# Will this change to a Trainium2 kernel pass its check?

The kernel runs 3 model parts in a row (dcn, ernie, nllbd) on the 8 cores of one Trainium2 chip. It is written with Tile and Bass and kept as a source tree under src/, which a build step joins into one file. The check builds it, runs it in the instruction-level simulator with the race detector on, and compares the outputs with a reference. The source before the change passes.

## The change

~~~diff
--- a/src/common/consts.py
+++ b/src/common/consts.py
@@ -23,6 +23,7 @@
     ident, ones, masks, swap = (kit.sb(n) for n in ("ident", "ones", "masks", "swap"))
     nc.gpsimd.memset(ones[:], 1.0)
     nc.gpsimd.memset(kit.sb("power")[:], -0.5)
+    nc.gpsimd.memset(kit.sb("fence")[:], 1.0)
     nc.gpsimd.affine_select(out=ident[:], in_=ones[:], pattern=[[-1, P]], compare_op=ALU.is_equal, fill=0.0, base=0, channel_multiplier=1)
     nc.gpsimd.memset(kit.sb("ones32")[:], 1.0)
     nc.gpsimd.tensor_copy(out=kit.sb("ident32")[:], in_=ident[:])
--- a/src/common/pipeline.py
+++ b/src/common/pipeline.py
@@ -12,7 +12,7 @@
         self.kit, self.total = kit, 0
         self.filled, self.emptied = (kit.tc.alloc_semaphore(name) for name in ("filled", "emptied"))
         self.steps = Steps(kit, "steps", kit.nc.vector)
-    def run(self, name: str, engine, fills, empty, tensors: list) -> None:
+    def run(self, name: str, engine, fills, empty, tensors: list, pieces: list = ()) -> None:
         done: dict = {}
         with self.kit.tc.tile_critical(name=name, done=done):
             count = 0
@@ -22,5 +22,7 @@
                 last.then_inc(self.filled, 1)
                 engine.wait_ge(self.filled, self.total)
                 empty(count - 1).then_inc(self.emptied, 1)
-            done[(self.emptied, count)] = tensors
+            for i, piece in enumerate(pieces[: count - 1]):
+                done[(self.emptied, i + 1)] = [piece]
+            done[(self.emptied, count)] = [*tensors, *pieces[count - 1 :]]
 
--- a/src/dcn/cross.py
+++ b/src/dcn/cross.py
@@ -3,16 +3,19 @@
 from src.dcn.plan import KO
 def sources(kit, layer: int) -> list:
     return [kit.sb("dcn.xT")] if layer == 0 else [kit.sb("dcn.x1T"), kit.sb("dcn.x1T.other")]
+def weights(kit, layer: int) -> list:
+    return [kit.sb(f"dcn.c0.{i}") for i in range(KO)] if layer == 0 else [kit.sb("dcn.c1.0")]
 def products(kit, layer: int) -> list:
-    weight, tiles = kit.sb(f"dcn.c{layer}.0"), sources(kit, layer)
+    tiles, ws = sources(kit, layer), weights(kit, layer)
     rhs = [tile[:, :, k, :] for tile in tiles for k in range(2 * KO // len(tiles))]
-    return [(lambda n, k=k: weight[:, k, n * P : (n + 1) * P], rhs[k]) for k in range(2 * KO)]
+    per = 2 * KO // len(ws)
+    return [(lambda n, k=k: ws[k // per][:, k % per, n * P : (n + 1) * P], rhs[k]) for k in range(2 * KO)]
 def start(kit, ring) -> list:
     tiles = banks(ring, KO)
     begin(kit, tiles, products(kit, 0), who=slice(0, 1))
     return tiles
 def run(kit, layer: int, tiles: list) -> None:
-    nc, weight = kit.nc, kit.sb(f"dcn.c{layer}.0")
+    nc = kit.nc
     first, out = kit.sb("dcn.firstT"), kit.sb(f"dcn.x{layer + 1}T")
     prev = first if layer == 0 else kit.sb("dcn.x1T")
     parts = [kit.sb("dcn.part", i) for i in range(len(tiles))]
@@ -28,7 +31,7 @@
             steps.need(products[j])
             last = nc.vector.tensor_tensor(out=out[:, :, n, :], in0=parts[i][:, j], in1=prev[:, :, n, :], op=ALU.add)
         return last
-    touched = [weight, *sources(kit, layer), first, out, kit.sb("dcn.cols"), *tiles, *parts]
+    touched = [*weights(kit, layer), *sources(kit, layer), first, out, kit.sb("dcn.cols"), *tiles, *parts]
     filling = fills(kit, tiles, products(kit, layer), starts=layer > 0, who=slice(None) if layer else slice(1, 2))
     kit.pipeline.run(f"dcn_c{layer}", nc.vector, filling, empty, unique(touched))
     if layer == 0:
--- a/src/dcn/deep.py
+++ b/src/dcn/deep.py
@@ -3,15 +3,14 @@
 from src.dcn.config import WHO
 from src.dcn.pairs import banks, begin, crossed, fills
 from src.dcn.plan import KH, KO
-def _relu(kit, name: str, tiles: list, filling, out, bias: str, sources: list) -> None:
+def _relu(kit, name: str, tiles: list, filling, outs: list, bias: str, sources: list) -> None:
     def empty(i: int):
         for j in range(2):
-            n = 2 * i + j
-            last = kit.nc.scalar.activation(out=out[:, :, n, :], in_=tiles[i][:, j], func=ACT.Relu, bias=kit.vec.col(bias, n), scale=1.0)
+            last = kit.nc.scalar.activation(out=outs[i][:, :, j, :], in_=tiles[i][:, j], func=ACT.Relu, bias=kit.vec.col(bias, 2 * i + j), scale=1.0)
         return last
-    kit.pipeline.run(name, kit.nc.scalar, filling, empty, [*sources, out, kit.sb("dcn.cols"), *tiles])
+    kit.pipeline.run(name, kit.nc.scalar, filling, empty, [*sources, kit.sb("dcn.cols"), *tiles], outs)
 def first(kit, ring) -> None:
-    xT, out = kit.sb("dcn.xT"), kit.sb("dcn.h1T")
+    xT, outs = kit.sb("dcn.xT"), [kit.sb(f"dcn.h1T.{i}") for i in range(KH // 2)]
     weights = [kit.sb(f"dcn.d1.{half}") for half in range(2)]
     tiles = banks(ring, KH)
     def filling():
@@ -19,35 +18,38 @@
             w, n0 = weights[i // 2], 2 * (i % 2)
             terms = [(lambda n, k=k: w[:, k, (n0 + n) * P : (n0 + n + 1) * P], xT[:, :, k, :]) for k in range(KD)]
             yield from fills(kit, [tile], terms)
-    _relu(kit, "dcn_d1", tiles, filling(), out, "dcn_b_d1", [xT, *weights])
-    kit.net.swap_pairs("dcn.h1T.other", crossed(out))
-def _second(kit, part: int) -> list:
-    w, hidden = kit.sb(f"dcn.d2.{part}"), kit.sb(("dcn.h1T", "dcn.h1T.other")[part])
-    return [(lambda n, k=k: w[:, k, n * P : (n + 1) * P], hidden[:, :, k, :]) for k in range(KH)]
+    _relu(kit, "dcn_d1", tiles, filling(), outs, "dcn_b_d1", [xT, *weights])
+    for half in range(2):
+        pieces = [crossed(outs[2 * half + i], slice(2 * i, 2 * i + 2)) for i in range(2)]
+        kit.net.swap_pairs(f"dcn.h1T.other.{half}", [piece for both in pieces for piece in both])
+def _second(kit, part: int, blocks=range(KH)) -> list:
+    w = kit.sb(f"dcn.d2.{part}")
+    hidden = lambda k: kit.sb(f"dcn.h1T.{k // 2}")[:, :, k % 2] if part == 0 else kit.sb(f"dcn.h1T.other.{k // 4}")[:, :, k % 4]
+    return [(lambda n, k=k: w[:, k, n * P : (n + 1) * P], hidden(k)) for k in blocks]
 def start_second(kit, ring) -> list:
     tiles = banks(ring, KO)
     begin(kit, tiles, _second(kit, 0))
     return tiles
 def second(kit, tiles: list) -> None:
-    touched = [kit.sb("dcn.h1T.other"), kit.sb("dcn.d2.1")]
-    _relu(kit, "dcn_d2", tiles, fills(kit, tiles, _second(kit, 1), starts=False), kit.sb("dcn.h2T"), "dcn_b_d2", touched)
+    half = KH // 2
+    begin(kit, tiles, _second(kit, 1, range(half)), starts=False)
+    outs = [kit.sb(f"dcn.h2T.{i}") for i in range(KO // 2)]
+    filling = fills(kit, tiles, _second(kit, 1, range(half, KH)), starts=False, by_bank=True)
+    _relu(kit, "dcn_d2", tiles, filling, outs, "dcn_b_d2", [kit.sb("dcn.h1T.other.1"), kit.sb("dcn.d2.1")])
 def last(kit, ring) -> list:
-    nc, h2T, out = kit.nc, kit.sb("dcn.h2T"), kit.sb("dcn.sum.out")
-    own = []
-    for who in reversed(range(WHO)):
-        for half in range(2):
-            cols = slice(half * HALF, (half + 1) * HALF)
-            ps = ring.next((P, HALF), F32)
-            pairs = [(h2T[:, who, k, :], kit.sb(f"dcn.d3.{half}")[:, k, :]) for k in range(KO)]
-            if who:
-                accumulate(nc, ps[:], pairs)
-                copy = nc.vector.tensor_copy if half else nc.scalar.copy
-                copy(out=out[:, cols], in_=ps[:])
-            else:
-                rows = [kit.vec.row(name, half * HALF, HALF) for name in ("dcn_b_n", "dcn_b_d3")]
-                accumulate(nc, ps[:], [(kit.sb("ones")[:1, :], row) for row in rows] + pairs, last=False)
-                own.append(ps)
-        if who:
-            kit.net.swap_pairs("dcn.sum.in", [(lambda landing: landing, out[:])])
+    nc, out = kit.nc, kit.sb("dcn.sum.out")
+    halves = [slice(half * HALF, (half + 1) * HALF) for half in range(2)]
+    pairs = lambda who, half: [(kit.sb(f"dcn.h2T.{k // 2}")[:, who, k % 2, :], kit.sb(f"dcn.d3.{half}")[:, k, :]) for k in range(KO)]
+    other, own = ([ring.next((P, HALF), F32) for _ in halves] for _ in range(2))
+    for ps, cols in zip(own, halves):
+        accumulate(nc, ps[:], [(kit.sb("ones")[:2, :], kit.sb("dcn.two")[:, cols])], last=False)
+    for half, cols in enumerate(halves):
+        ps = other[half]
+        accumulate(nc, ps[:], pairs(1, half))
+        copy = nc.vector.tensor_copy if half else nc.scalar.copy
+        copy(out=out[:, cols], in_=ps[:])
+    kit.net.swap_pairs("dcn.sum.in", [(lambda landing: landing, out[:])])
+    for half, ps in enumerate(own):
+        accumulate(nc, ps[:], pairs(0, half), first=False, last=False)
     return own
 
--- a/src/dcn/pairs.py
+++ b/src/dcn/pairs.py
@@ -2,17 +2,19 @@
 from src.dcn.config import TOKENS, WHO
 def banks(ring, n_tiles: int) -> list:
     return [ring.next((P, 2, WHO, TOKENS), F32) for _ in range(n_tiles // 2)]
-def fills(kit, tiles: list, terms: list, starts: bool = True, stops: bool = True, who: slice = slice(None)):
-    for t, (weight, rhs) in enumerate(terms):
-        for n in range(2 * len(tiles)):
-            begins, ends = t == 0 and n % 2 == 0, t == len(terms) - 1 and n % 2 == 1
-            out = tiles[n // 2][:, n % 2, who, :]
-            mm = kit.nc.tensor.matmul(out, lhsT=weight(n), rhs=rhs[:, who, :], start=starts and begins, stop=stops and ends)
-            if stops and ends:
-                yield mm
-def begin(kit, tiles: list, terms: list, who: slice = slice(None)) -> None:
-    for _ in fills(kit, tiles, terms, stops=False, who=who):
+def fills(kit, tiles: list, terms: list, starts: bool = True, stops: bool = True, who: slice = slice(None), by_bank: bool = False):
+    blocks = [range(2 * i, 2 * i + 2) for i in range(len(tiles))] if by_bank else [range(2 * len(tiles))]
+    for some in blocks:
+        for t, (weight, rhs) in enumerate(terms):
+            for n in some:
+                begins, ends = t == 0 and n % 2 == 0, t == len(terms) - 1 and n % 2 == 1
+                out = tiles[n // 2][:, n % 2, who, :]
+                mm = kit.nc.tensor.matmul(out, lhsT=weight(n), rhs=rhs[:, who, :], start=starts and begins, stop=stops and ends)
+                if stops and ends:
+                    yield mm
+def begin(kit, tiles: list, terms: list, who: slice = slice(None), starts: bool = True) -> None:
+    for _ in fills(kit, tiles, terms, starts, stops=False, who=who):
         pass
-def crossed(src) -> list:
-    return [(lambda out, to=1 - who: out[:, to], src[:, who]) for who in range(WHO)]
+def crossed(src, at: slice = slice(None)) -> list:
+    return [(lambda out, to=1 - who: out[:, to, at], src[:, who]) for who in range(WHO)]
 
--- a/src/dcn/plan.py
+++ b/src/dcn/plan.py
@@ -7,18 +7,21 @@
 KO, KH = OWN // P, HIDDEN // P
 GROUPS = [
     Group("dcn.cols", {"dcn_b_c0": OWN, "dcn_b_d1": HIDDEN, "dcn_b_c1": OWN, "dcn_b_d2": OWN}, "dcn.in", "dcn.in", "dcn.c1"),
-    Group("dcn.rows", dict.fromkeys(("dcn_b_c2", "dcn_b_n", "dcn_b_d3"), D), "dcn.in", "", "dcn.c2"),
+    Group("dcn.rows", {"dcn_b_c2": D}, "dcn.in", "", "dcn.c2"),
 ]
 WEIGHTS = {"c0": (KD, OWN, "c0"), "d1": (KD, HIDDEN, "d1"), "c1": (KD, OWN, "c1"), "d2": (2 * KH, OWN, "c1"), "c2": (KD, D, "c2"), "d3": (KO, D, "d3")}
 def pieces(name: str) -> list[tuple[str, int, int]]:
     k_tiles, columns, _ = WEIGHTS[name]
+    if name == "c0":
+        return [(f"dcn.c0.{i}", 2 * i, 0) for i in range(k_tiles // 2)]
     if name == "d3":
         return [(f"dcn.d3.{i}", 0, i * HALF) for i in range(2)]
     return [(f"dcn.{name}.{i}", k, c) for i, (k, c) in enumerate((k, c) for k in range(0, k_tiles, KD) for c in range(0, columns, HALF))]
 def slots() -> list[Slot]:
     out = []
     for name, (k_tiles, _, stage) in WEIGHTS.items():
-        out += [Slot(slot, (P, min(k_tiles, KD), HALF), BF16, "dcn.in", f"dcn.{stage}") for slot, _, _ in pieces(name)]
+        deep = 2 if name == "c0" else min(k_tiles, KD)
+        out += [Slot(slot, (P, deep, HALF), BF16, "dcn.in", f"dcn.{stage}") for slot, _, _ in pieces(name)]
     return out + [
         Slot("dcn.x", (P, D), BF16, "dcn.in", "dcn.c2"),
         Slot("dcn.x.other", (P, D), BF16, "dcn.in", "dcn.in"),
@@ -27,8 +30,9 @@
         Slot("dcn.x1T", (P, WHO, KO, TOKENS), BF16, "dcn.c0", "dcn.c1"),
         Slot("dcn.x2T", (P, WHO, KO, TOKENS), BF16, "dcn.c1", "dcn.c2"),
         Slot("dcn.part", (P, 2, WHO, TOKENS), F32, "dcn.c0", "dcn.c1", copies=2),
-        Slot("dcn.h1T", (P, WHO, KH, TOKENS), BF16, "dcn.d1", "dcn.d2"),
-        Slot("dcn.h2T", (P, WHO, KO, TOKENS), BF16, "dcn.c1", "dcn.d3"),
+        *(Slot(f"dcn.h1T.{i}", (P, WHO, 2, TOKENS), BF16, "dcn.d1", "dcn.c1") for i in range(KH // 2)),
+        *(Slot(f"dcn.h2T.{i}", (P, WHO, 2, TOKENS), BF16, "dcn.c1", "dcn.d3") for i in range(KO // 2)),
+        Slot("dcn.two", (2, D), BF16, "dcn.in", "dcn.d3"),
         Slot("dcn.sum.out", (P, D), BF16, "dcn.d3", "dcn.c2"),
         Slot("dcn.x3", (P, D), F32, "dcn.c2", "dcn.c2"),
         Slot("dcn.gain", (P, D), BF16, "dcn.d1", "dcn.c2"),
@@ -40,7 +44,7 @@
 def landings(born: str) -> list[Slot]:
     return [
         Slot("dcn.x1T.other", (P, WHO, KO, TOKENS), BF16, born, "dcn.c1"),
-        Slot("dcn.h1T.other", (P, WHO, KH, TOKENS), BF16, born, "dcn.c1"),
+        *(Slot(f"dcn.h1T.other.{i}", (P, WHO, KH // 2, TOKENS), BF16, born, "dcn.c1") for i in range(2)),
         Slot("dcn.x2T.other", (P, KO, TOKENS), BF16, born, "dcn.c2"),
         Slot("dcn.sum.in", (P, D), BF16, born, "dcn.c2"),
     ]
@@ -50,7 +54,8 @@
         def source(kit):
             cols = kit.ins[f"dcn_w_{name}"][:, column : column + HALF]
             if name in ("c0", "d1", "d3"):
-                return cols.rearrange("(k p) n -> p k n", p=P)
+                blocks = cols.rearrange("(k p) n -> p k n", p=P)
+                return blocks[:, first_k : first_k + 2, :] if name == "c0" else blocks
             which = kit.parity if half == 0 else 1 - kit.parity
             halves = cols.rearrange("(h k p) n -> p h k n", h=2, p=P)
             return halves[:, bass.ds(which, 1), :, :].rearrange("p h k n -> p (h k) n")
@@ -61,6 +66,7 @@
     return Load(slot, tuple((lambda tile, h=h: tile[:, h * half : (h + 1) * half, :], rows(h)) for h in range(2)))
 def loads() -> dict[str, list[Load]]:
     gain = whole("dcn.gain", lambda kit: kit.ins["dcn_g_n"].partition_broadcast(P))
-    out = {"cols": [GROUPS[0].load()], "rows": [GROUPS[1].load(), gain]}
+    two = [(lambda tile, i=i: tile[i : i + 1, :], lambda kit, i=i: kit.ins[("dcn_b_n", "dcn_b_d3")[i]].unsqueeze(0)) for i in range(2)]
+    out = {"cols": [GROUPS[0].load()], "two": [Load("dcn.two", tuple(two))], "rows": [GROUPS[1].load(), gain]}
     return out | {name: [_piece(name, *piece) for piece in pieces(name)] for name in WEIGHTS}
 
--- a/src/dcn/tail.py
+++ b/src/dcn/tail.py
@@ -32,10 +32,12 @@
     for cols in HALVES:
         x3 = kit.sb("dcn.x3")[:, cols]
         kit.nc.vector.scalar_tensor_tensor(out=x3, in0=x3, scalar=mean, in1=kit.sb("dcn.gain")[:, cols], op0=ALU.subtract, op1=ALU.mult)
+def total(kit, sums) -> None:
+    for cols, ps in zip(HALVES, sums):
+        accumulate(kit.nc, ps[:], [(kit.sb("ident")[:], kit.sb("dcn.sum.in")[:, cols])], first=False)
 def finish(kit, sums) -> None:
-    nc, x3, y, ident = kit.nc, kit.sb("dcn.x3"), kit.sb("dcn.y"), kit.sb("ident")
+    nc, x3, y = kit.nc, kit.sb("dcn.x3"), kit.sb("dcn.y")
     for half, (cols, ps) in enumerate(zip(HALVES, sums)):
-        accumulate(nc, ps[:], [(ident[:], kit.sb("dcn.sum.in")[:, cols])], first=False)
         nc.vector.scalar_tensor_tensor(out=y[:, cols], in0=x3[:, cols], scalar=kit.sb("dcn.rstd")[:], in1=ps[:], op0=ALU.mult, op1=ALU.add)
         junk, total = kit.sb("ernie.junk", half)[:], kit.sb("ernie.ss")[:, half : half + 1]
         if half:
--- a/src/ernie/enter.py
+++ b/src/ernie/enter.py
@@ -25,14 +25,17 @@
     root(kit, ss[:, 0:1], P)
     yield DVE, 0.4, yT[:]
     gain(FIRST)
-    rstd = yield from spread(kit, ring, ss[:, 0:1], kit.sb("ernie.diag")[:], kit.sb("perm32")[:])
     for part in range(PARTS):
+        if part < 2:
+            some = (FIRST, REST)[part]
+            rstd = yield from spread(kit, ring, ss[:, 0:1], kit.sb("ernie.diag")[:, some], kit.sb("perm32")[:, some])
         if part == 1:
             yield DVE, 0.8, yT[:]
             gain(REST)
         yield DVE, 0.4, rstd[:]
         cols = slice(part * SHARE, (part + 1) * SHARE)
-        over = rstd[:, cols].unsqueeze(1).broadcast_to([P, KD, SHARE])
+        at = slice(cols.start - some.start, cols.stop - some.start)
+        over = rstd[:, at].unsqueeze(1).broadcast_to([P, KD, SHARE])
         nc.vector.tensor_tensor(out=kit.sb(f"ernie.hT.{'abc'[part]}")[:], in0=gained[:, :, cols], in1=over, op=ALU.mult)
         if part == 0:
             yield POOL, 0.1, kit.sb("ernie.hT.a")[:]
--- a/src/plan.py
+++ b/src/plan.py
@@ -38,7 +38,7 @@
     held = lambda event, *groups: [replace(load, after=event) for group in groups for load in group]
     return [
         *d["c0"], *d["cols"],
-        *held("dcn.x", d["d1"][:1]), *d["d1"][1:], *d["d2"][:1], *d["c1"], *d["d2"][1:], *d["d3"], *d["rows"][:1], *d["c2"], *d["rows"][1:],
+        *held("dcn.x", d["d1"][:1]), *d["d1"][1:], *d["d2"][:1], *d["c1"], *d["two"], *d["d2"][1:], *d["d3"], *d["rows"][:1], *d["c2"], *d["rows"][1:],
         *e["cols"], *e["rope"], *n["vectors"][:1], *n["vectors"][2:], *e["heads"], *n["memory"],
         *held("ernie.hT.all.a", e["out"], n["vectors"][1:2], e["up"], e["down"]),
         *held("ernie.h2T.all.a", n["narrow"], n["out"]),
--- a/src/schedule.py
+++ b/src/schedule.py
@@ -5,6 +5,7 @@
 from src.common.mm import warm
 from src.common.vectors import Vectors
 from src.common.model import PE, POOL
+from src.common.norms import root
 from src.common.weave import AFTER, Chain, weave
 from src.dcn import cross, deep, pairs, tail
 from src.dcn import enter as dcn_enter
@@ -72,10 +73,12 @@
     kit.enter("dcn.d3")
     sums = deep.last(kit, kit.ring(4, 4))
     kit.enter("dcn.c2")
+    root(kit, kit.sb("fence")[:1, 1:2], 1)
     tail.cross(kit, kit.ring(0, 4))
+    tail.total(kit, sums)
     tail.norm(kit)
     rope.double(kit)
-    warm(kit, 44)
+    warm(kit, 40)
     kit.vec.turn("ernie.cols", kit.ring(3, 1))
     kit.model.reset()
     tail.finish(kit, sums)
~~~

## Review

The diff touches the memory plan, the pipeline's done list, swaps and ring banks. What does src/schedule.py run in what order around the dcn part?

~~~text
$ cat -n src/schedule.py | sed -n '1,80p'
1	from src import plan
2	from src.common import consts, exchange, outputs
3	from src.common.dims import D, SHARE
4	from src.common.kit import Kit
5	from src.common.mm import warm
6	from src.common.vectors import Vectors
7	from src.common.model import PE, POOL
8	from src.common.weave import AFTER, Chain, weave
9	from src.dcn import cross, deep, pairs, tail
10	from src.dcn import enter as dcn_enter
11	from src.ernie import attention, mlp, oproj, qkv, rope
12	from src.ernie import enter as ernie_enter
13	from src.ernie import leave as ernie_leave
14	from src.ernie.config import A, B, C, QUERIES
15	from src.nllbd import attend, columns, memory, narrow
16	from src.nllbd import enter as nllbd_enter
17	from src.nllbd import leave as nllbd_leave
18	from src.nllbd import mlp as nllbd_mlp
19	OUTPUTS = {"out0": (4, SHARE), "out1.a": (1, SHARE // 2), "out1.e": (1, SHARE // 2), "out1.b": (1, SHARE), "out1.c": (1, SHARE)}
20	EXCHANGES = {
21	    "ernie.hT.all.a": 8.0, "ernie.osum.in.a": 6.0, "ernie.h2T.all.a": 5.2, "ernie.part.in.a": 5.2,
22	    "nllbd.in": 5.5, "nllbd.part.in.o": 4.8, "nllbd.x.all.o": 4.8, "nllbd.part.in.co": 4.8, "nllbd.x.all.co": 4.8,
23	    "nllbd.part.in.down": 4.4,
24	}
25	def run(tc, ins, outs) -> None:
26	    with tc.sbuf_pool(name="sbuf", bufs=1) as sbuf, tc.psum_pool(name="psum", bufs=1) as psum, tc.manual_schedule():
27	        kit = Kit(tc, ins, outs, sbuf, psum, plan.STAGES, plan.slots(), plan.loads())
28	        kit.vec = Vectors(kit, plan.GROUPS)
29	        landings = {name: kit.sb(name)[:] for name in plan.LANDINGS}
30	        landings |= {name: outputs.landing(kit, name, *sizes) for name, sizes in OUTPUTS.items()}
31	        with exchange.opened(kit, landings) as kit.net:
32	            dcn(kit)
33	            kit.exchanges, kit.outputs = EXCHANGES, make_outputs(kit)
34	            weave(kit, chains(kit))
35	            kit.enter("end.fill")
36	            kit.outputs["out1.c"].finish(fence=True)
37	            nllbd_leave.finish(kit)
38	        kit.enter("end")
39	        print("MODEL", kit.model.trace_log)
40	        print("LOG", kit.model.free[PE], [(n, round(t, 1)) for n, t in kit.log])
41	def make_outputs(kit) -> dict:
42	    y0, ya, yb, yc = (kit.sb(name) for name in ("dcn.y", "ernie.y.a", "ernie.y.b", "ernie.y.c"))
43	    half, out = SHARE // 2, lambda name, *args, **more: outputs.Output(kit, name, *args, **more)
44	    every = [
45	        out("out0", y0[:], 0, 0, blocks=4, pieces=4),
46	        out("out1.a", ya[:], 1, 0, part=(1, 2)),
47	        out("out1.e", yb[:half, :], 1, 0, part=(0, 2)),
48	        out("out1.b", yb[half:, :], 1, 1),
49	        out("out1.c", yc[:], 1, 2),
50	    ]
51	    return {o.name: o for o in every}
52	def dcn(kit) -> None:
53	    consts.make(kit)
54	    dcn_enter.load(kit)
55	    kit.enter("dcn.in")
56	    warm(kit, 76)
57	    turns = kit.ring(2, 4)
58	    dcn_enter.turned(kit, turns, 0)
59	    kit.enter("dcn.c0")
60	    tiles = cross.start(kit, kit.ring(0, 2))
61	    dcn_enter.turned(kit, turns, 1)
62	    dcn_enter.own_channels(kit)
63	    kit.vec.turn("dcn.cols", kit.ring(6, 1))
64	    cross.run(kit, 0, tiles)
65	    kit.enter("dcn.d1")
66	    deep.first(kit, kit.ring(2, 4))
67	    kit.enter("dcn.d2")
68	    sums = deep.start_second(kit, kit.ring(2, 2))
69	    kit.enter("dcn.c1")
70	    cross.run(kit, 1, pairs.banks(kit.ring(0, 2), 4))
71	    deep.second(kit, sums)
72	    kit.enter("dcn.d3")
73	    sums = deep.last(kit, kit.ring(4, 4))
74	    kit.enter("dcn.c2")
75	    tail.cross(kit, kit.ring(0, 4))
76	    tail.norm(kit)
77	    rope.double(kit)
78	    warm(kit, 44)
79	    kit.vec.turn("ernie.cols", kit.ring(3, 1))
80	    kit.model.reset()
~~~

The lines of src/schedule.py did not show fence, which the diff writes in src/common/consts.py. What do its slots and memsets say?

~~~text
$ cat -n src/common/consts.py | sed -n '1,60p'
1	from src.common.arena import Slot
2	from src.common.dims import ALU, BF16, F32, P
3	MASKED = -(2.0**100)
4	ERNIE = 96
5	ORDER = ((5, 8, 16), (1, 8, 16), (2, 4, 32), (3, 4, 32))
6	def slots(first: str, last: str, rope_last: str, perm_last: str) -> list[Slot]:
7	    return [
8	        Slot("ident", (P, P), BF16, first, last),
9	        Slot("ones", (P, P), BF16, first, last),
10	        Slot("ident32", (P, P), F32, first, last),
11	        Slot("ones32", (P, P), F32, first, last),
12	        Slot("masks", (P, 3, P), BF16, first, last),
13	        Slot("perm", (P, ERNIE), BF16, first, perm_last),
14	        Slot("perm32", (P, ERNIE), F32, first, perm_last),
15	        Slot("power", (P, 1), F32, first, last),
16	        Slot("swap", (P, P // 2, 2), BF16, first, rope_last),
17	        Slot("warm", (P, 256), BF16, first, last),
18	        Slot("fence", (1, 8), F32, first, last),
19	    ]
20	def make(kit) -> None:
21	    nc = kit.nc
22	    nc.vector.memset(kit.sb("warm")[:], 0.0)
23	    ident, ones, masks, swap = (kit.sb(n) for n in ("ident", "ones", "masks", "swap"))
24	    nc.gpsimd.memset(ones[:], 1.0)
25	    nc.gpsimd.memset(kit.sb("power")[:], -0.5)
26	    nc.gpsimd.affine_select(out=ident[:], in_=ones[:], pattern=[[-1, P]], compare_op=ALU.is_equal, fill=0.0, base=0, channel_multiplier=1)
27	    nc.gpsimd.memset(kit.sb("ones32")[:], 1.0)
28	    nc.gpsimd.tensor_copy(out=kit.sb("ident32")[:], in_=ident[:])
29	    nc.gpsimd.memset(masks[:], 0.0)
30	    for i in range(3):
31	        out = masks[:, i, :]
32	        nc.gpsimd.affine_select(out=out, in_=out, pattern=[[-1, P]], compare_op=ALU.is_ge, fill=MASKED, base=-(i % 2), channel_multiplier=1)
33	    nc.gpsimd.memset(swap[:, :, 0], -1.0)
34	    nc.gpsimd.memset(swap[:, :, 1], 1.0)
35	    half = [[-2, P // 2]]
36	    nc.gpsimd.affine_select(out=swap[:, :, 0], in_=swap[:, :, 0], pattern=half, compare_op=ALU.is_equal, fill=0.0, base=-1, channel_multiplier=1)
37	    nc.gpsimd.affine_select(out=swap[:, :, 1], in_=swap[:, :, 1], pattern=half, compare_op=ALU.is_equal, fill=0.0, base=0, channel_multiplier=1)
38	    at = 0
39	    for start, step, count in ORDER:
40	        for name in ("perm", "perm32"):
41	            nc.gpsimd.tensor_copy(out=kit.sb(name)[:, at : at + count], in_=ident[:, start : start + (count - 1) * step + 1 : step])
42	        at += count
43	def diagonal(kit, rows: int = P):
44	    return kit.sb("masks")[:rows, 0, :rows]
~~~

fence is a (1, 8) F32 slot that lives from dcn.in to end, so column 1 is inside it and the new memset writes it. The first lines give these hazards: (A) piece-wise done counts, (B) two swaps of the h1T halves, (C) the split c0 slots and their bytes, (D) dcn.two and the lost rows, (E) fence, (F) sums banks across total, (G) two spreads. For A, what does src/common/pipeline.py count?

~~~text
$ cat -n src/common/pipeline.py | sed -n '1,40p'
1	class Steps:
2	    def __init__(self, kit, name: str, engine):
3	        self.engine, self.sem, self.count = engine, kit.tc.alloc_semaphore(name), 0
4	    def did(self, inst) -> int:
5	        inst.then_inc(self.sem, 1)
6	        self.count += 1
7	        return self.count
8	    def need(self, step: int) -> None:
9	        self.engine.wait_ge(self.sem, step)
10	class Pipeline:
11	    def __init__(self, kit):
12	        self.kit, self.total = kit, 0
13	        self.filled, self.emptied = (kit.tc.alloc_semaphore(name) for name in ("filled", "emptied"))
14	        self.steps = Steps(kit, "steps", kit.nc.vector)
15	    def run(self, name: str, engine, fills, empty, tensors: list) -> None:
16	        done: dict = {}
17	        with self.kit.tc.tile_critical(name=name, done=done):
18	            count = 0
19	            for last in fills:
20	                self.total += 1
21	                count += 1
22	                last.then_inc(self.filled, 1)
23	                engine.wait_ge(self.filled, self.total)
24	                empty(count - 1).then_inc(self.emptied, 1)
25	            done[(self.emptied, count)] = tensors
~~~

pipeline.py waits on filled with a running total, but emptied is passed in done with a count that restarts per section. The diff makes several thresholds on one semaphore. Do the pages under docs say what a listed tile waits for, and how the section's counters are treated?

~~~text
$ grep -rnE 'tile_critical|done=|done\[' docs
(library or docs, not printed)
~~~

The grep pointed to docs/trainium-docs/programming-models/02-tile.md lines 118 to 160: values count from the section's entry, and whole tiles must be listed. What do those lines require of several keys and of the last value?

~~~text
$ cat -n docs/trainium-docs/programming-models/02-tile.md | sed -n '118,168p'
(library or docs, not printed)
~~~

For A the page says that a listed tile is finished at its value counted from the section's entry, that an increment is held back as long as the count of the section before it is incomplete, and that the kernel has to list true values. For C and D, what do the slots, groups and loads of src/dcn/plan.py say before the change?

~~~text
$ cat -n src/dcn/plan.py | sed -n '1,70p'
1	from concourse import bass
2	from src.common.arena import Slot
3	from src.common.dims import BF16, D, F32, HALF, KD, P
4	from src.common.stream import Load, whole
5	from src.common.vectors import Group
6	from src.dcn.config import HIDDEN, OWN, TOKENS, WHO
7	KO, KH = OWN // P, HIDDEN // P
8	GROUPS = [
9	    Group("dcn.cols", {"dcn_b_c0": OWN, "dcn_b_d1": HIDDEN, "dcn_b_c1": OWN, "dcn_b_d2": OWN}, "dcn.in", "dcn.in", "dcn.c1"),
10	    Group("dcn.rows", dict.fromkeys(("dcn_b_c2", "dcn_b_n", "dcn_b_d3"), D), "dcn.in", "", "dcn.c2"),
11	]
12	WEIGHTS = {"c0": (KD, OWN, "c0"), "d1": (KD, HIDDEN, "d1"), "c1": (KD, OWN, "c1"), "d2": (2 * KH, OWN, "c1"), "c2": (KD, D, "c2"), "d3": (KO, D, "d3")}
13	def pieces(name: str) -> list[tuple[str, int, int]]:
14	    k_tiles, columns, _ = WEIGHTS[name]
15	    if name == "d3":
16	        return [(f"dcn.d3.{i}", 0, i * HALF) for i in range(2)]
17	    return [(f"dcn.{name}.{i}", k, c) for i, (k, c) in enumerate((k, c) for k in range(0, k_tiles, KD) for c in range(0, columns, HALF))]
18	def slots() -> list[Slot]:
19	    out = []
20	    for name, (k_tiles, _, stage) in WEIGHTS.items():
21	        out += [Slot(slot, (P, min(k_tiles, KD), HALF), BF16, "dcn.in", f"dcn.{stage}") for slot, _, _ in pieces(name)]
22	    return out + [
23	        Slot("dcn.x", (P, D), BF16, "dcn.in", "dcn.c2"),
24	        Slot("dcn.x.other", (P, D), BF16, "dcn.in", "dcn.in"),
25	        Slot("dcn.xT", (P, WHO, KD, TOKENS), BF16, "dcn.in", "dcn.d1"),
26	        Slot("dcn.firstT", (P, WHO, KO, TOKENS), BF16, "dcn.in", "dcn.c1"),
27	        Slot("dcn.x1T", (P, WHO, KO, TOKENS), BF16, "dcn.c0", "dcn.c1"),
28	        Slot("dcn.x2T", (P, WHO, KO, TOKENS), BF16, "dcn.c1", "dcn.c2"),
29	        Slot("dcn.part", (P, 2, WHO, TOKENS), F32, "dcn.c0", "dcn.c1", copies=2),
30	        Slot("dcn.h1T", (P, WHO, KH, TOKENS), BF16, "dcn.d1", "dcn.d2"),
31	        Slot("dcn.h2T", (P, WHO, KO, TOKENS), BF16, "dcn.c1", "dcn.d3"),
32	        Slot("dcn.sum.out", (P, D), BF16, "dcn.d3", "dcn.c2"),
33	        Slot("dcn.x3", (P, D), F32, "dcn.c2", "dcn.c2"),
34	        Slot("dcn.gain", (P, D), BF16, "dcn.d1", "dcn.c2"),
35	        Slot("dcn.stat", (P, 4, 6), F32, "dcn.c2", "dcn.c2"),
36	        Slot("dcn.mv", (P, 2), F32, "dcn.c2", "dcn.c2"),
37	        Slot("dcn.rstd", (P, 1), F32, "dcn.c2", "dcn.c2"),
38	        Slot("dcn.y", (P, D), BF16, "dcn.c2", "end"),
39	    ]
40	def landings(born: str) -> list[Slot]:
41	    return [
42	        Slot("dcn.x1T.other", (P, WHO, KO, TOKENS), BF16, born, "dcn.c1"),
43	        Slot("dcn.h1T.other", (P, WHO, KH, TOKENS), BF16, born, "dcn.c1"),
44	        Slot("dcn.x2T.other", (P, KO, TOKENS), BF16, born, "dcn.c2"),
45	        Slot("dcn.sum.in", (P, D), BF16, born, "dcn.c2"),
46	    ]
47	def _piece(name: str, slot: str, first_k: int, column: int) -> Load:
48	    k_tiles = WEIGHTS[name][0]
49	    def rows(half: int):
50	        def source(kit):
51	            cols = kit.ins[f"dcn_w_{name}"][:, column : column + HALF]
52	            if name in ("c0", "d1", "d3"):
53	                return cols.rearrange("(k p) n -> p k n", p=P)
54	            which = kit.parity if half == 0 else 1 - kit.parity
55	            halves = cols.rearrange("(h k p) n -> p h k n", h=2, p=P)
56	            return halves[:, bass.ds(which, 1), :, :].rearrange("p h k n -> p (h k) n")
57	        return source
58	    if name not in ("c1", "c2"):
59	        return whole(slot, rows(first_k // KD))
60	    half = k_tiles // 2
61	    return Load(slot, tuple((lambda tile, h=h: tile[:, h * half : (h + 1) * half, :], rows(h)) for h in range(2)))
62	def loads() -> dict[str, list[Load]]:
63	    gain = whole("dcn.gain", lambda kit: kit.ins["dcn_g_n"].partition_broadcast(P))
64	    out = {"cols": [GROUPS[0].load()], "rows": [GROUPS[1].load(), gain]}
65	    return out | {name: [_piece(name, *piece) for piece in pieces(name)] for name in WEIGHTS}
~~~

With the diff, these lines give four c0 pieces of two k blocks, and dcn.two living to dcn.d3 on its own two rows; closing C and D needs the placement. What does src/common/arena.py do with lifetimes of overlapping stages, and does it bound the size?

~~~text
$ cat -n src/common/arena.py | sed -n '1,80p'
1	from dataclasses import dataclass
2	from src.common.dims import BANK, BANKS, P, size_of
3	ALIGN = 32
4	MARGINS = ((16.0, 20.0), (12.0, 15.0), (8.0, 15.0), (5.0, 12.0), (1.0, 10.0))
5	@dataclass(frozen=True)
6	class Stage:
7	    name: str
8	    start: float
9	    end: float
10	    chain: int = 0
11	@dataclass(frozen=True)
12	class Slot:
13	    name: str
14	    shape: tuple
15	    dtype: object
16	    born: str
17	    dies: str
18	    copies: int = 1
19	    @property
20	    def stride(self) -> int:
21	        n = size_of(self.dtype)
22	        for d in self.shape[1:]:
23	            n *= d
24	        return -(-n // ALIGN) * ALIGN
25	    @property
26	    def nbytes(self) -> int:
27	        return self.stride * self.copies
28	def place(slots: list[Slot], stages: list[Stage], margins=MARGINS[-1]) -> tuple[dict[str, int], int]:
29	    near, far = margins
30	    at = {s.name: (i, s) for i, s in enumerate(stages)}
31	    life = {}
32	    for s in slots:
33	        (a, born), (b, dies) = at[s.born], at[s.dies]
34	        assert s.name not in life and born.start <= dies.end, s.name
35	        life[s.name] = (a, born, b, dies)
36	    def before(x, y) -> bool:
37	        (_, _, end, dies), (start, born, _, _) = x, y
38	        if dies.chain == born.chain:
39	            return end < start and dies.end + near <= born.start
40	        return dies.end + far <= born.start
41	    def apart(x, y) -> bool:
42	        return before(x, y) or before(y, x)
43	    done: list[tuple[int, int, tuple]] = []
44	    offsets = {}
45	    for slot in sorted(slots, key=lambda s: (-s.nbytes, life[s.name][0], life[s.name][2])):
46	        mine = life[slot.name]
47	        busy = sorted((lo, hi) for lo, hi, other in done if not apart(mine, other))
48	        start = 0
49	        for lo, hi in busy:
50	            if start + slot.nbytes <= lo:
51	                break
52	            start = max(start, hi)
53	        offsets[slot.name] = start
54	        done.append((start, start + slot.nbytes, mine))
55	    return offsets, max(hi for _, hi, _ in done)
56	class Ring:
57	    def __init__(self, arena: "Arena", first: int, count: int, more: tuple = ()):
58	        assert first + count <= BANKS
59	        self.arena, self.banks, self.count, self.turn = arena, [*range(first, first + count), *more], count + len(more), 0
60	    def next(self, shape, dtype, name: str = "ps"):
61	        nbytes = size_of(dtype)
62	        for d in shape[1:]:
63	            nbytes *= d
64	        wide = -(-nbytes // BANK)
65	        if self.turn % self.count + wide > self.count:
66	            self.turn = 0
67	        bank = self.banks[self.turn % self.count]
68	        self.turn = (self.turn + wide) % self.count
69	        return self.arena.bank(bank, shape, dtype, name)
70	class Arena:
71	    def __init__(self, sbuf, psum, slots: list[Slot], stages: list[Stage], limit: int):
72	        self.sbuf, self.psum = sbuf, psum
73	        self.slots = {s.name: s for s in slots}
74	        for margins in MARGINS:
75	            self.offsets, self.total = place(slots, stages, margins)
76	            if self.total <= limit:
77	                break
78	        assert self.total <= limit, f"the plan takes {self.total} bytes of a partition, {limit} are there"
79	        self.tiles: dict[tuple[str, int], object] = {}
80	        self.bank_of: dict[str, int] = {}
~~~

The arena gives bytes by stage times with margins and bounds the total by a limit, and rings wrap by bank. For B, what stands in src/common/exchange.py from line 41 on, on sends, waits and landed?

~~~text
$ cat -n src/common/exchange.py | sed -n '41,120p'
41	                send()
42	    def _broadcast(self, name: str, src, **form) -> None:
43	        if name not in self.kit.exchanges and self.last:
44	            self._touch(self.last)
45	            self.last = None
46	        model, out, sem = self.kit.model, self.landings[name], self.sem[name]
47	        inc = self.cc.remote_dma_broadcast_einops(out, src, remote_sem=sem, **form)
48	        self.cc.wait_inc(sem, inc, acquire=[out])
49	        start = max(model.free[POOL], model.when_written(src))
50	        model.free[POOL] = start + 0.05
51	        nbytes = out.nbytes() / RATE
52	        if name in self.kit.exchanges:
53	            arrival = start + self.kit.exchanges[name] + 0.5 * max(0.0, self.rings_free - start)
54	        else:
55	            arrival = max(start, self.rings_free) + nbytes + FIXED
56	        self.rings_free = max(start, self.rings_free) + nbytes
57	        model.arrives(out, arrival)
58	        self.kit.flags.add(f"{name}.sent")
59	        if name in self.kit.exchanges:
60	            model.readers[out.tensor.name] = lambda inst: self._read(name, inst)
61	            self.last = name
62	    def gather(self, name: str, src, pattern: str, sizes=None) -> None:
63	        self._broadcast(name, src, repeat=pattern, sizes=sizes)
64	    def scatter(self, name: str, src, pattern: str, sizes=None) -> None:
65	        self._broadcast(name, src, rearrange=pattern, sizes=sizes)
66	    def landed(self, name: str):
67	        if f"{name}.sent" not in self.kit.flags:
68	            yield AFTER, f"{name}.sent"
69	    def swap_pairs(self, name: str, pieces: list) -> None:
70	        out, sem = self.landings[name], self.sem[name]
71	        for arm in self.kit.tc.SwitchCoreId([ARM]):
72	            for piece, src in pieces:
73	                self.cc.remote_dma(piece(out), src, remote_sem=sem, **target(arm, arm.logical % CORES ^ 1))
74	        self.cc.wait_inc(sem, ALL_ENGINES * len(pieces), acquire=[out])
75	    def to_first(self, name: str, piece, src) -> None:
76	        sem = self.sem[name]
77	        for arm in self.kit.tc.SwitchCoreId([ARM]):
78	            rank = arm.logical % CORES
79	            if rank:
80	                self.cc.remote_dma(piece(rank), src, remote_sem=sem, **target(arm, 0))
81	        self.rings_free = max(self.kit.model.now, self.rings_free) + (CORES - 1) * src.nbytes() / RATE
82	    def end_first(self, name: str, pieces: int) -> None:
83	        out, sem = self.landings[name], self.sem[name]
84	        for arm in self.kit.tc.SwitchCoreId([ARM]):
85	            if arm.logical % CORES == 0:
86	                self.cc.wait_inc(sem, pieces * sum(incoming(arm, r) for r in range(1, CORES)), acquire=[out])
87	@contextmanager
88	def opened(kit, landings: dict):
89	    with kit.tc.collective(replica_groups=GROUPS, shared_outs=list(landings.values()), sems=len(landings)) as cc:
90	        yield Exchange(kit, cc, landings)
~~~

swap_pairs sends each piece with one remote semaphore per landing and waits for 16 increments per piece, so h1T.other.0 and h1T.other.1 have their own counts of 64; the landings and their sems grow by one. The diff moves the closing products of the sums ahead of norm, on banks given by ring(4, 4). For F, what bank does warm in src/common/mm.py write?

~~~text
$ cat -n src/common/mm.py | sed -n '1,40p'
1	from src.common.dims import F32, P
2	from src.common.model import FAST, LEAST, PE, Emptied
3	WARM_BANK, DUMMY = 5, 128
4	def busy(count: int, columns: int) -> float:
5	    return count * max(LEAST, columns * FAST)
6	def accumulate(nc, out, pairs, first: bool = True, last: bool = True):
7	    done, pairs = [], list(pairs)
8	    for i, (lhsT, rhs) in enumerate(pairs):
9	        done.append(nc.tensor.matmul(out, lhsT=lhsT, rhs=rhs, start=first and i == 0, stop=last and i == len(pairs) - 1))
10	    return done[0]
11	def in_units(nc, ps, out, pairs, columns: int, unit: float = 0.6, first: bool = True, last: bool = True):
12	    pairs = list(pairs)
13	    step = max(1, round(unit / busy(1, columns)))
14	    for a in range(0, len(pairs), step):
15	        part = pairs[a : a + step]
16	        yield PE, busy(len(part), columns), *([Emptied(ps)] if a == 0 and first else []), part[0][1], part[-1][1], part[0][0]
17	        accumulate(nc, out, part, first and a == 0, last and a + step >= len(pairs))
18	def turn(kit, ps, src, rows: int) -> None:
19	    kit.nc.tensor.transpose(out=ps, in_=src, identity=kit.sb("ident")[:rows, :rows])
20	def token_major(kit, ps, lhsT, k_tiles: int, weight, rows=()):
21	    nc, ones = kit.nc, kit.sb("ones")
22	    tokens = ps.shape[0]
23	    pairs = [(ones[:1, :tokens], row) for row in rows] + [(lhsT(k), weight(k)) for k in range(k_tiles)]
24	    return accumulate(nc, ps, pairs)
25	def warm(kit, count: int = 1) -> None:
26	    if count > 0:
27	        some = kit.sb("warm")
28	        ps = kit.arena.bank(WARM_BANK, (P, DUMMY), F32, "ps_warm")
29	        kit.model.for_nobody = True
30	        accumulate(kit.nc, ps[:], [(some[:, :P], some[:, :DUMMY])] * count)
31	        kit.model.for_nobody = False
~~~

Warm writes bank 5, while own sums of ring(4, 4) are third and fourth, banks 6 and 7, so F is closed for warm. For G, what does src/ernie/enter.py do with ring banks, FIRST and REST between the parts?

~~~text
$ cat -n src/ernie/enter.py | sed -n '1,50p'
1	from src.common.dims import ALU, BF16, D, HALF, KD, P, SHARE
2	from src.common.mm import busy
3	from src.common.model import DVE, PE, POOL, SCALAR, Emptied
4	from src.common.norms import root, spread
5	from src.ernie.config import EPS, MINE, PARTS
6	FIRST, REST = slice(0, SHARE), slice(SHARE, MINE)
7	def run(kit, ring):
8	    nc, y, yT, ss, gained = kit.nc, kit.sb("dcn.y"), kit.sb("ernie.y0T"), kit.sb("ernie.ss"), kit.sb("ernie.y0g")
9	    def gain(cols: slice) -> None:
10	        over = kit.vec.cols("ernie_g_a", KD, cols.stop - cols.start)
11	        nc.vector.tensor_tensor(out=gained[:, :, cols], in0=yT[:, :, cols], in1=over, op=ALU.mult)
12	    for half in range(2):
13	        ps = ring.next((P, 4, MINE), BF16)
14	        yield PE, busy(4, P), Emptied(ps), y[:, half * HALF : (half + 1) * HALF]
15	        for i in range(4):
16	            k = half * 4 + i
17	            nc.tensor.transpose(out=ps[:, i, :], in_=y[:, k * P : (k + 1) * P], identity=kit.sb("perm")[:])
18	        yield (DVE if half else SCALAR), 0.35, ps[:]
19	        copy = nc.vector.tensor_copy if half else nc.scalar.copy
20	        copy(out=yT[:, half * 4 : half * 4 + 4, :], in_=ps[:])
21	    yield DVE, 0.2, ss[:]
22	    nc.vector.tensor_tensor(out=ss[:, 0:1], in0=ss[:, 0:1], in1=ss[:, 1:2], op=ALU.add)
23	    nc.vector.tensor_scalar(out=ss[:, 0:1], in0=ss[:, 0:1], scalar1=1.0 / D, scalar2=EPS, op0=ALU.mult, op1=ALU.add)
24	    yield POOL, 0.6, ss[:]
25	    root(kit, ss[:, 0:1], P)
26	    yield DVE, 0.4, yT[:]
27	    gain(FIRST)
28	    rstd = yield from spread(kit, ring, ss[:, 0:1], kit.sb("ernie.diag")[:], kit.sb("perm32")[:])
29	    for part in range(PARTS):
30	        if part == 1:
31	            yield DVE, 0.8, yT[:]
32	            gain(REST)
33	        yield DVE, 0.4, rstd[:]
34	        cols = slice(part * SHARE, (part + 1) * SHARE)
35	        over = rstd[:, cols].unsqueeze(1).broadcast_to([P, KD, SHARE])
36	        nc.vector.tensor_tensor(out=kit.sb(f"ernie.hT.{'abc'[part]}")[:], in0=gained[:, :, cols], in1=over, op=ALU.mult)
37	        if part == 0:
38	            yield POOL, 0.1, kit.sb("ernie.hT.a")[:]
39	            gather(kit, 0)
40	def gather(kit, part: int) -> None:
41	    name = "abc"[part]
42	    kit.net.gather(f"ernie.hT.all.{name}", kit.sb(f"ernie.hT.{name}")[:], "R p k t -> S p R k t")
~~~

G now takes bank 3 for the second spread: who else runs in banks 2 and 3 during ernie.norm?

~~~text
$ cat -n src/schedule.py | sed -n '80,159p'
80	    kit.model.reset()
81	    tail.finish(kit, sums)
82	def long_chain(kit):
83	    high, stage, landed = kit.ring(6, 2), kit.stage, kit.net.landed
84	    y0, y1a = kit.outputs["out0"], kit.outputs["out1.a"]
85	    kit.hooks = {
86	        "ernie.hT.all.a": [lambda: ernie_enter.gather(kit, 1)],
87	        "ernie.osum.in.a": [lambda: ernie_enter.gather(kit, 2)],
88	        "ernie.h2T.all.a": [lambda: y0.send(1)],
89	        "nllbd.in": [lambda: y0.send(1)],
90	        "nllbd.part.in.o": [y1a.own],
91	        "nllbd.x.all.co": [y0.finish, y1a.finish],
92	    }
93	    yield from stage("ernie.norm", ernie_enter.run(kit, kit.ring(0, 4)))
94	    yield from rope.tables(kit, kit.ring(2, 2))
95	    yield PE, 0.2
96	    kit.vec.turn("nllbd.turned", kit.ring(7, 1))
97	    yield from stage("nllbd.mem", memory.turned(kit, kit.ring(0, 2)))
98	    yield from stage("ernie.qkv.a", qkv.run(kit, high, QUERIES["a"]))
99	    yield from stage("ernie.attn.a", attention.attend(kit, "a", (0,), high, high, high))
100	    yield from stage("ernie.o.a", oproj.run(kit, high, A))
101	    yield from stage("ernie.x1.a", oproj.norm(kit, high, A))
102	    yield PE, 0.2
103	    kit.vec.turn("nllbd.norms", high)
104	    yield from stage("ernie.up.a", mlp.up(kit, high, A))
105	    yield from stage("ernie.down.a", mlp.down(kit, high, A))
106	    y0.own()
107	    yield from stage("ernie.out.a", ernie_leave.run(kit, high, A))
108	    yield from stage("nllbd.in", nllbd_enter.send(kit))
109	    halves, stats = yield from nllbd_enter.begin(kit)
110	    yield from narrow.norm(kit, high, halves, stats, "a")
111	    yield from columns.start(kit)
112	    yield from stage("nllbd.qkv", narrow.qkv(kit, high))
113	    yield from stage("nllbd.attn", attend.own(kit, high))
114	    yield from stage("nllbd.o", residual(kit, high, "o"))
115	    yield from stage("nllbd.cq", narrow.norm(kit, high, *columns.gathered(kit, "o"), "c"))
116	    yield from narrow.cross_q(kit, high)
117	    yield AFTER, "nllbd.ckv"
118	    yield from stage("nllbd.cattn", attend.cross(kit, high))
119	    yield from stage("nllbd.co", residual(kit, high, "co"))
120	    yield from stage("nllbd.up", narrow.norm(kit, high, *columns.gathered(kit, "co"), "m"))
121	    yield from nllbd_mlp.up(kit, high)
122	    yield from stage("nllbd.down", nllbd_mlp.down(kit, high))
123	    ps = yield from columns.bias(kit, high, "down")
124	    yield from stage("nllbd.out", nllbd_leave.run(kit, ps))
125	def residual(kit, ring, name: str):
126	    ps = yield from columns.bias(kit, ring, name)
127	    yield from columns.add(kit, ps, name, kit.sb("nllbd.x")[:])
128	    yield from columns.gather(kit, name)
129	def chains(kit) -> list[Chain]:
130	    every = (norm_chain(kit, kit.ring(5, 1)), long_chain(kit), attention_chain(kit, kit.ring(0, 3)), light_chain(kit, kit.ring(3, 2)))
131	    return [Chain(rank, groups) for rank, groups in enumerate(every)]
132	def norm_chain(kit, ring):
133	    landed = kit.net.landed
134	    def stage(name: str, groups):
135	        kit.warm_bank_taken = True
136	        yield from kit.stage(name, groups)
137	        kit.warm_bank_taken = False
138	    for c in (B, C):
139	        yield from landed(f"ernie.osum.in.{c.name}")
140	        yield from stage(f"ernie.x1.{c.name}", oproj.norm(kit, ring, c))
141	    yield from landed("ernie.part.in.b")
142	    yield from stage("ernie.out.b", ernie_leave.run(kit, ring, B))
143	    for name in ("out1.e", "out1.b"):
144	        yield POOL, 0.1
145	        kit.outputs[name].send()
146	        kit.outputs[name].own()
147	    yield from landed("ernie.part.in.c")
148	    for name in ("out1.e", "out1.b"):
149	        kit.outputs[name].finish()
150	    yield from stage("ernie.out.c", ernie_leave.run(kit, ring, C))
151	    yield POOL, 0.1
152	    kit.outputs["out1.c"].send()
153	    kit.outputs["out1.c"].own()
154	def attention_chain(kit, ring):
155	    stage = kit.stage
156	    rings = kit.ring(0, 2), kit.ring(2, 1), kit.ring(2, 1)
157	    yield AFTER, "ernie.qkv.a"
158	    yield AFTER, "ernie.qkv.e"
159	    yield from stage("ernie.attn.e", attention.attend(kit, "e", (1,), *rings))
~~~

rope starts after ernie.norm in the same chain. What does light_chain in src/schedule.py wait for before banks 3 and 4?

~~~text
$ cat -n src/schedule.py | sed -n '159,190p'
159	    yield from stage("ernie.attn.e", attention.attend(kit, "e", (1,), *rings))
160	    for c, blocks in ((B, (2, 3)), (C, (4, 5))):
161	        yield AFTER, f"ernie.qkv.{c.name}"
162	        yield from stage(f"ernie.attn.{c.name}", attention.attend(kit, c.name, blocks, *rings))
163	        yield from stage(f"ernie.o.{c.name}", oproj.run(kit, ring, c))
164	def light_chain(kit, ring):
165	    stage, landed = kit.stage, kit.net.landed
166	    yield AFTER, "nllbd.mem"
167	    yield from stage("ernie.qkv.e", qkv.run(kit, ring, QUERIES["e"]))
168	    for name in "bc":
169	        yield from landed(f"ernie.hT.all.{name}")
170	        yield from stage(f"ernie.qkv.{name}", qkv.run(kit, ring, QUERIES[name]))
171	    yield from stage("nllbd.ckv", memory.products(kit, ring))
172	    for c in (B, C):
173	        yield from landed(f"ernie.h2T.all.{c.name}")
174	        yield from stage(f"ernie.up.{c.name}", mlp.up(kit, ring, c))
175	        yield from stage(f"ernie.down.{c.name}", mlp.down(kit, ring, c))
~~~

light_chain waits AFTER nllbd.mem, which long_chain runs after ernie.norm, so banks 3 and 4 are free for the second spread. A limit on sems stays open. Does the changed kernel pass?

## Verdict

1. The change splits c0, h1T, its landing and h2T, frees h1T and h2T pieces at their own emptied counts, moves two biases to dcn.two, starts the own sums early, and splits the ernie spread.
2. Counts: done[(emptied, count)] named all tiles before. Now piece i stands at i+1. empty(i) increments after the writes of outs[i], and the Tile page counts from the section's entry. Input tiles keep the last count. Closed.
3. Swaps: each half has its own landing and semaphore, four pieces and 16 * 4 increments. swap_pairs traces its wait after its sends. The columns that the swaps fill in each landing match the k // 4 and k % 4 by which part 1 of _second reads them. Closed, except a limit on semaphores, which stays open and is weighed as small.
4. Memory: h1T pieces live to dcn.c1, h2T to dcn.d3, dcn.two from dcn.in to dcn.d3, the stage of its reads; arena.py keeps them apart. The cross.py lines outside the diff were not read and the total against the limit was not computed: open, likely harmless.
5. Loads: the slots of the added loads (the dcn.c0 pieces and dcn.two) are born at dcn.in, so these loads likely wait for no earlier tenant.
6. PSUM: own sums are in banks 6 and 7; warm writes 5, tail.cross 0 to 3. The second spread takes bank 3, and light_chain starts after nllbd.mem. Closed.
7. fence: consts writes all 8 columns with 1.0 before root reads column 1. Closed.
8. The weightiest risk is the early release at piece counts; it holds, so the kernel likely passes.

Forecast: passes.

## The check

~~~text
tile_stack_dcn_ernie_nllbd.py: 43 modules, 2006 lines
Relative error of output 0 in the simulator: 3.301e-03
Relative error of output 1 in the simulator: 4.540e-03
Relative error of output 2 in the simulator: 5.675e-03
1 passed
~~~

## What the pass rests on

The check passed, so the piece counts and the rest hold. The candidate is the count of h1T.1, which the first swap reads. How do the changed lines of src/common/pipeline.py read?

~~~text
$ cat -n src/common/pipeline.py | sed -n '15,28p'
15	    def run(self, name: str, engine, fills, empty, tensors: list, pieces: list = ()) -> None:
16	        done: dict = {}
17	        with self.kit.tc.tile_critical(name=name, done=done):
18	            count = 0
19	            for last in fills:
20	                self.total += 1
21	                count += 1
22	                last.then_inc(self.filled, 1)
23	                engine.wait_ge(self.filled, self.total)
24	                empty(count - 1).then_inc(self.emptied, 1)
25	            for i, piece in enumerate(pieces[: count - 1]):
26	                done[(self.emptied, i + 1)] = [piece]
27	            done[(self.emptied, count)] = [*tensors, *pieces[count - 1 :]]
~~~

Lines 25 to 27 show that each early piece has its own key. It is open whether the swap of h1T.1 rests on count 2 of emptied, or whether some other wait covers it.

The value i + 1 in done makes the Pool queue hold the send of dcn.h1T.1 in the first h1T swap until the second Relu pair on the scalar engine is written. With all early pieces of dcn_d1 listed at value 1, that send waits for the first pair alone, so the remote DMA can read dcn.h1T.1 while the activations write it. The d2 products likely do not reach this: their banks 2 and 3 belonged to d1 tiles, listed at the last value. A data race should be reported between a send and an activation.

~~~diff
--- a/src/common/pipeline.py
+++ b/src/common/pipeline.py
@@ -23,6 +23,6 @@
                 engine.wait_ge(self.filled, self.total)
                 empty(count - 1).then_inc(self.emptied, 1)
             for i, piece in enumerate(pieces[: count - 1]):
-                done[(self.emptied, i + 1)] = [piece]
+                done.setdefault((self.emptied, 1), []).append(piece)
             done[(self.emptied, count)] = [*tensors, *pieces[count - 1 :]]
 
~~~

The build should succeed and the simulator should stop with a RaceCondition, likely on dcn_h1T_1_0, between the remote DMA of the first h1T swap and the Relu activation; the same bytes may instead be reported as uninitialized.

~~~text
tile_stack_dcn_ernie_nllbd.py: 43 modules, 2006 lines
E   concourse.bass_interp.WorkerRaceCondition: Worker process crashed during simulation: 4 (exit code 1)
E   Worker 4 raised bass_rust.RaceCondition: Single-core race (core 3)
E   READ(dcn_h1T_1_0_1557) without proper synchronization with prior op WRITE(dcn_h1T_1_0_1557) which is Activation instruction #6, but this READ is only synchronized with Activation instructions through #5. The current op is SDMA packets on hostgen queue block 1 (after this core's REBASE #1) engines 0,1,2,3,4,5,6,7,8,9,10,11,12,13,14,15 (#5 on engine 0).
E   Prior Instruction I-1602 : ACT Activation wait:S[filled]>=4 out=[dt.bfloat16@dcn_h1T_1_0_1557_set:[[512, 128], [256, 2], [1, 128]]] in=[dt.float32@ps_1561_set:[[512, 128], [1, 256]], dt.float32@dcn_cols_0_426_set+6:[[20, 128], [1, 1]], 1, 0] func=ActivationFunctionType.Relu  layer=timed_kernel
E   Current Instruction I-1675 :  PL RemoteDMAHostgenTriggerAnt out=[dt.bfloat16@dcn_h1T_other_0_0_107_set+768:[[1024, 128], [1, 256]]] in=[dt.bfloat16@dcn_h1T_1_0_1557_set:[[512, 128], [1, 256]]] local_sem_update=SyncUpdate(sync_type='semaphore', id=148, ant_name='DMAHOSTGEN1_88', update_mode='sem-add-imm', update_value=16, update_reg=None) dma_engine_masks=[65535] alu_ops=[0] n_srcs=[1] n_dsts=[1] dst_core_ids=[6] dst_routing_ids=[0] dst_write_sems=[113] dst_write_sem_names=['collective_1_88'] src_core_ids=[256] src_read_sems=[256] src_read_sem_names=['']  layer=timed_kernel
E   Prior WRITE AP: PhysicalAccessPattern(ap=[[512, 128], [256, 2], [1, 128]], offset=0, dtype=dt.bfloat16, dynamic_ap_info=None, memref='dcn_h1T_1_0_1557', memsetref='dcn_h1T_1_0_1557_set', shape_register=None, bass_ap=None)
E   Current READ AP: PhysicalAccessPattern(ap=[[512, 128], [1, 256]], offset=0, dtype=dt.bfloat16, dynamic_ap_info=None, memref='dcn_h1T_1_0_1557', memsetref='dcn_h1T_1_0_1557_set', shape_register=None, bass_ap=None)
E   Shadow view of prior WRITE:232
E   Shadow view of current READ:370
E   Prior Instruction Traceback:
E     File "test_sim_stack_dcn_ernie_nllbd.py", line 1161, in test_tile_stack_dcn_ernie_nllbd
E       _rtest()
E     File "test_sim_stack_dcn_ernie_nllbd.py", line 867, in test_tile_stack_dcn_ernie_nllbd
E       _ret = tile_stack_dcn_ernie_nllbd_kernel(tc, ins, outs)
E     File "src/main.py:20, in tile_stack_dcn_ernie_nllbd_kernel
E       schedule__run(tc, ins, outs)
E     File "src/schedule.py:33, in schedule__run
E       schedule__dcn(kit)
E     File "src/schedule.py:67, in schedule__dcn
E       dcn_deep__first(kit, kit.ring(2, 4))
E     File "src/dcn/deep.py:21, in dcn_deep__first
E       dcn_deep___relu(kit, "dcn_d1", tiles, filling(), outs, "dcn_b_d1", [xT, *weights])
E     File "src/dcn/deep.py:11, in dcn_deep___relu
E       kit.pipeline.run(name, kit.nc.scalar, filling, empty, [*sources, kit.sb("dcn.cols"), *tiles], outs)
E     File "src/common/pipeline.py:24, in run
E       empty(count - 1).then_inc(self.emptied, 1)
E     File "src/dcn/deep.py:9, in empty
E       last = kit.nc.scalar.activation(out=outs[i][:, :, j, :], in_=tiles[i][:, j], func=common_dims__ACT.Relu, bias=kit.vec.col(bias, 2 * i + j), scale=1.0)
E     File "src/common/model.py:112, in timed
E       inst = call(*args, **kwargs)
E   Current Instruction Traceback:
E     File "test_sim_stack_dcn_ernie_nllbd.py", line 1161, in test_tile_stack_dcn_ernie_nllbd
E       _rtest()
E     File "test_sim_stack_dcn_ernie_nllbd.py", line 867, in test_tile_stack_dcn_ernie_nllbd
E       _ret = tile_stack_dcn_ernie_nllbd_kernel(tc, ins, outs)
E     File "src/main.py:20, in tile_stack_dcn_ernie_nllbd_kernel
E       schedule__run(tc, ins, outs)
E     File "src/schedule.py:33, in schedule__run
E       schedule__dcn(kit)
E     File "src/schedule.py:67, in schedule__dcn
...
E       self.cc.remote_dma(piece(out), src, remote_sem=sem, **common_exchange__target(arm, arm.logical % common_dims__CORES ^ 1))
E     File "concourse/tile.py", line 1128, in remote_dma
E   caused by RuntimeError: in instruction I-1675: OpDebugInfo(OpDebugInfoData { op_name: None, tensorizer_id: None, filename: Some("tile_stack_dcn_ernie_nllbd.py"), lineno: Some(1127), bass_funcname: Some("common_exchange__Exchange.swap_pairs"), kernel_name: Some("test_tile_stack_dcn_ernie_nllbd:timed_kernel"), 
1 failed
~~~

## Why

In src/common/pipeline.py the changed kernel lists early pieces in done at their own counts of the semaphore emptied; dcn.h1T.1 stands at 2, reached after the activations that write it. The first h1T swap in src/dcn/deep.py sends this tile. With every early piece listed at 1, the run stopped with a RaceCondition on core 3: the send's read of dcn.h1T.1 was only synchronized through Activation instruction #5, while the prior write was #6. The runs isolate neither the counts of the other pieces nor the PSUM banks, the dcn.c0 pieces or dcn.two. In these runs, h1T tiles listed at a count reached after their last write held, and dcn.h1T.1 listed at an earlier count raced with its send.

Read before the verdict: src/schedule.py:1-80, src/common/consts.py:1-60, src/common/pipeline.py:1-40, docs/trainium-docs/programming-models/02-tile.md:118-168, src/dcn/plan.py:1-70, src/common/arena.py:1-80, src/common/exchange.py:41-120, src/common/mm.py:1-40, src/ernie/enter.py:1-50, src/schedule.py:80-159, src/schedule.py:159-190.
